# Will this change to a Trainium2 kernel pass its check?

The kernel runs 3 model parts in a row (gemma, jetmoe, whisper) on the 8 cores of one Trainium2 chip. It is written with Tile and Bass and kept as a source tree under src/, which a build step joins into one file. The check builds it, runs it in the instruction-level simulator with the race detector on, and compares the outputs with a reference. The source before the change passes.

## The change

~~~diff
--- a/src/common/order.py
+++ b/src/common/order.py
@@ -11,9 +11,6 @@
 def start_after(tc, what, earlier, reason="keep bulk loads out of the exchange's way"):
     data = mybir.DependencyInfo(mybir.DependencyClass.Sync, mybir.DependencyReason.DATA)
     tc.add_manual_dep(what, earlier.ins.name, data, reason=reason)
-def ignore(tc, later, earlier, reason):
-    for one in earlier:
-        tc.declare_no_dep(later.ins, one.ins, reason=reason)
 def hold(engine, tiles):
     engine.keepalive_nop([engine.lower_ap(tile[:]) for tile in tiles])
 def look_back(nc, tiles):
--- a/src/common/plan.py
+++ b/src/common/plan.py
@@ -44,7 +44,9 @@
     return {f"slot{i}": span for i, span in enumerate(spans)}
 _JETMOE = {
     "shared": _at(_GEMMA, "mixT", 0, 16896),
-    **_slots(("mixT", 16896, 1), ("w0", 0, 3), ("w1", 0, 1), ("work", 0, 2), ("wr", 0, 1), ("wd", 0, 3), ("h2", 0, 2)),
+    **_slots(
+        ("mixT", 16896, 1), ("w0", 0, 3), ("w1", 0, 1), ("work", 0, 2), ("wr", 0, 1), ("wd", 0, 3), ("h2", 0, 2)
+    ),
     "xT": _at(_GEMMA, "w1", 8192, 16384),
     "xrest": _at(_GEMMA, "mixT", 25088, 2048),
     "early": _at(_GEMMA, "work", 16384, 5504),
--- a/src/gemma/order_mlp.py
+++ b/src/gemma/order_mlp.py
@@ -44,24 +44,22 @@
         gate_up_wide(k, g, j, 3 * (g - 1) + j)
 def down_tile(k, t, hand_on, meanwhile=lambda: None):
     chunks, last = partial(k, t), t == NT - 1
+    run(chunks, 2)
+    if t > 1:
+        output_columns(k, t - 2)
     run(chunks, 1)
     if t > 1:
-        share(k, t - 2, "z")
-    run(chunks, 2)
+        hand_on(t - 2)
     meanwhile()
     run(chunks, 1)
-    if t > 1:
-        output_columns(k, t - 2)
-    if last:
+    if t:
         sum_parts(k, t - 1)
     run(chunks)
+    if t and not last:
+        share(k, t - 1, "z")
     send_parts(k, t)
     if last:
         share(k, t - 1, "z")
-    if t > 1:
-        hand_on(t - 2)
-    if t and not last:
-        sum_parts(k, t - 1)
 def end(k):
     k.ex_out.settle()
     k.map.free("keep", "mine", "part1", "parts")
--- a/src/whisper/self_attn.py
+++ b/src/whisper/self_attn.py
@@ -2,7 +2,7 @@
 from src.common.exchange import slots
 from src.common.matmul import accumulate, copy, product, turn_out
 from src.common.norms import divide_rows, exponentials, negative_max
-from src.common.types import ACT, ALU, BF16, DVE, P
+from src.common.types import ACT, ALU, DVE, P
 from src.whisper.config import CW, NK, QW, SCALE, T
 def project_qkv(k, n):
     if n == 0:
~~~

## Review

The change reorders down_tile in src/gemma/order_mlp.py, removes ignore from src/common/order.py, reflows a list in src/common/plan.py and drops an import in src/whisper/self_attn.py. What does order_mlp.py hold around down_tile before the change, and which functions does it import for share, sum_parts and send_parts?

~~~text
$ cat -n src/gemma/order_mlp.py | sed -n '1,80p'
1	from src.common.order import run
2	from src.gemma.config import NT
3	from src.gemma.down import output_columns, partial, send_parts, sum_parts
4	from src.gemma.loads import load_down, load_gate_up
5	from src.gemma.mlp import gate_up, gate_up_wide
6	from src.gemma.oproj import mlp_input, mlp_scale, residual, share
7	from src.gemma.plan import place_hidden
8	def first_units(k):
9	    place_hidden(k)
10	    s0, s1, s2, s3 = (mlp_scale(k, t) for t in range(NT))
11	    u0, u1, u2, u3 = (gate_up(k, t) for t in range(NT))
12	    run(u0, 1)
13	    share(k, 2, "x")
14	    mlp_input(k, 2)
15	    run(u0, 1)
16	    residual(k, 3)
17	    run(u0, 1)
18	    run(s0, 1)
19	    share(k, 3, "x")
20	    mlp_input(k, 3)
21	    run(u1, 1)
22	    run(s0)
23	    run(u0)
24	    run(u1, 1)
25	    run(s1, 1)
26	    run(u1, 1)
27	    run(s1)
28	    run(u1)
29	    run(u2, 3)
30	    run(s2, 1)
31	    k.ex.settle()
32	    load_gate_up(k, 2, None)
33	    load_down(k)
34	    run(u3, 1)
35	    run(s2)
36	    run(u2)
37	    run(s3, 1)
38	    run(u3, 2)
39	    run(s3)
40	    run(u3)
41	    k.map.free("w0")
42	def other_units(k, g):
43	    for j in range(3):
44	        gate_up_wide(k, g, j, 3 * (g - 1) + j)
45	def down_tile(k, t, hand_on, meanwhile=lambda: None):
46	    chunks, last = partial(k, t), t == NT - 1
47	    run(chunks, 1)
48	    if t > 1:
49	        share(k, t - 2, "z")
50	    run(chunks, 2)
51	    meanwhile()
52	    run(chunks, 1)
53	    if t > 1:
54	        output_columns(k, t - 2)
55	    if last:
56	        sum_parts(k, t - 1)
57	    run(chunks)
58	    send_parts(k, t)
59	    if last:
60	        share(k, t - 1, "z")
61	    if t > 1:
62	        hand_on(t - 2)
63	    if t and not last:
64	        sum_parts(k, t - 1)
65	def end(k):
66	    k.ex_out.settle()
67	    k.map.free("keep", "mine", "part1", "parts")
~~~

Lines 45 to 64 gave the old order: for t > 1, share z for t-2 after the first chunk, output_columns for t-2 after the fourth and hand_on after send_parts; sum_parts for t-1 last on tiles 1 and 2, but before the last chunk on tile 3. The imports at lines 3 and 6 lead to src/gemma/down.py and src/gemma/oproj.py. What do partial, send_parts, sum_parts and output_columns read, write, allocate and free in down.py?

~~~text
$ cat -n src/gemma/down.py | sed -n '1,80p'
1	from src.common.exchange import slots
2	from src.common.handover import store_on_root
3	from src.common.matmul import accumulate, copy, scaled_sum
4	from src.common.norms import square_sum
5	from src.common.types import ACT, ALU, DVE, N_CORES, P, SP, ts
6	from src.gemma.config import COLS, D, NF, ROOT_D
7	from src.gemma.oproj import scale
8	CHUNKS = [slice(at, min(at + 512, D)) for at in range(0, D, 512)]
9	def partial(k, t):
10	    nc, part = k.nc, k.part[t % 2]
11	    k.ex_out.release(part)
12	    flat = part[:].rearrange("p s c -> p (s c)")
13	    for n, cols in enumerate(CHUNKS):
14	        ps = k.map.bank("y2", [P, cols.stop - cols.start], turn=len(CHUNKS) * t + n)
15	        pairs = [(k.hid[i // 3][:, i % 3, ts(t, P)], k.w_down[i][:, cols]) for i in range(NF)]
16	        accumulate(nc, ps[:], pairs)
17	        copy(nc, (DVE, ACT)[n % 2], flat[:, cols], ps[:])
18	        yield
19	def send_parts(k, t):
20	    k.ex_out.everyone(k.parts[t % 2][:], k.part[t % 2][:], rearrange="R p S c -> S p R c").wait()
21	def sum_parts(k, t):
22	    nc, y = k.nc, k.map.bank("y2_sum", [P, COLS], turn=t)
23	    accumulate(nc, y[:], [(k.const.ident[:], k.parts[t % 2][:, r, :]) for r in range(N_CORES)])
24	    square_sum(nc, y[:], k.mine[t][:, 2:3], k.junk[:], ROOT_D)
25	    nc.vector.tensor_tensor(out=k.y2[t % 2][:], in0=y[:], in1=k.g_m2[:], op=ALU.mult)
26	def output_columns(k, t):
27	    own = k.x1[:, t, :]
28	    scaled_sum(k.nc, own, k.y2[t % 2][:], scale(k, t, "z"), own)
29	    k.ex_out.everyone(k.out_all[t][:], own, **slots(1)).wait()
30	def store(k, t):
31	    rows = k.out[P * t : P * t + P, :]
32	    store_on_root(k, {SP: [(rows, k.out_all[t][:].rearrange("p r c -> p (r c)"))]})
~~~

down.py shows sum_parts writing k.mine[t] column 2 and k.y2[t % 2], output_columns reading k.y2[t % 2] and scale(k, t, "z"), and send_parts writing k.parts[t % 2] from k.part[t % 2]. The hazards to follow are the reuse of y2, part, parts and the z buffers, and exchange waits. How do share and scale in oproj.py work?

~~~text
$ cat -n src/gemma/oproj.py | sed -n '1,80p'
1	from src.common.handover import Turned
2	from src.common.matmul import accumulate_in_steps, copy, scaled_sum
3	from src.common.norms import rsqrt_of_rows, share_as_row, square_sum
4	from src.common.spread import diagonal, sum_rows
5	from src.common.types import ALU, DVE, P
6	from src.gemma.config import COLS, EPS, ROOT_D
7	def share(k, t, n):
8	    i, block = "yxz".index(n), k.ex_out if n == "z" else k.ex
9	    row, landing = k.row[n][32 * t : 32 * t + 1, :], k.rows[n][32 * t : 32 * t + 8, :]
10	    k.last_row = share_as_row(k, block, "row_" + n, k.mine[t][:, i : i + 1], row, landing, t)
11	def output_projection(k, t):
12	    nc = k.nc
13	    y = k.map.bank("y", [P, COLS], turn=t)
14	    pairs = [(k.mixT[t][:, i // 2, i % 2, :], k.wo[:, i, :]) for i in range(16)]
15	    yield from accumulate_in_steps(nc, y[:], pairs, (7,))
16	    square_sum(nc, y[:], k.mine[t][:, 0:1], k.junk[:], ROOT_D)
17	    nc.vector.tensor_tensor(out=k.yg[t][:], in0=y[:], in1=k.g_a2[:], op=ALU.mult)
18	def scale(k, t, n):
19	    i, eight = 2 * "yxz".index(n), slice(32 * t, 32 * t + 8)
20	    out = k.r[t][:, i : i + 2]
21	    return rsqrt_of_rows(k, "sum_" + n, k.rows[n][eight, :], k.const.ones32[eight, 0:1], EPS, out, t)
22	def residual(k, t):
23	    r = scale(k, t, "y")
24	    scaled_sum(k.nc, k.x1[:, t, :], k.yg[t][:], r, k.xs[:, t, :])
25	    square_sum(k.nc, k.x1[:, t, :], k.mine[t][:, 1:2], k.junk[:], ROOT_D)
26	def mlp_input(k, t):
27	    x1 = k.x1[:, t, :]
28	    sources = [lambda j: x1[:, j:256:2], lambda j: x1[:, 256 + j :: 2]]
29	    landings = k.h_main[:, t].rearrange("p (R j) q -> p R j q", j=2), k.h_rest[:, t]
30	    k.last_x1T = Turned(k, k.ex, (k.gm, k.gr), "x1T", t).send(sources, k.x1T[t], landings)
31	def mlp_scale(k, t):
32	    diagonal(k, k.diag[:], scale(k, t, "x"))
33	    yield
34	    ps = k.map.bank("r2", [P, P])
35	    sum_rows(k, ps[:], k.diag[:])
36	    copy(k.nc, DVE, k.r2[:, t, :], ps[:])
~~~

oproj.py shows share using k.ex_out for z, and scale reading k.rows and writing k.r[t]. Who calls down_tile, hand_on, sum_parts, send_parts and output_columns, and does anything in src/ still use the removed function ignore?

~~~text
$ grep -rnE 'down_tile|order_mlp|hand_on|sum_parts|send_parts|output_columns|ignore|BF16.*self_attn|meanwhile|declare_no_dep' src
src/jetmoe/order.py:71:def share_tile(k, b, meanwhile=lambda: None):
src/jetmoe/order.py:74:    meanwhile()
src/jetmoe/order.py:120:def finish_batch(k, i, hand_on):
src/jetmoe/order.py:122:    hand_on(k, i)
src/whisper/columns.py:20:def project_columns(k, region, tiles, res, name, X, ST, waiting, meanwhile):
src/whisper/columns.py:37:    meanwhile()
src/whisper/columns.py:50:def o_projection(k, waiting, meanwhile):
src/whisper/columns.py:53:    k.x1f = project_columns(k, "residual", tiles, k.res1, "x1", k.X1, k.ST1, waiting, meanwhile)
src/whisper/columns.py:54:def co_projection(k, meanwhile):
src/whisper/columns.py:59:    k.x2f = project_columns(k, "residual2", tiles, k.res2, "x2", k.X2, k.ST2, lambda: None, meanwhile)
src/schedule.py:5:from src.gemma.down import output_columns, store as store_gemma, sum_parts
src/schedule.py:7:from src.gemma.order_mlp import down_tile, end as end_gemma, first_units, other_units
src/schedule.py:40:    def hand_on(t):
src/schedule.py:44:    down_tile(g, 0, hand_on)
src/schedule.py:45:    down_tile(g, 1, hand_on)
src/schedule.py:47:    down_tile(g, 2, hand_on)
src/schedule.py:49:    down_tile(g, 3, hand_on, lambda: fourth_part(j))
src/schedule.py:58:    output_columns(g, 2)
src/schedule.py:59:    hand_on(2)
src/schedule.py:62:    sum_parts(g, 3)
src/schedule.py:66:    output_columns(g, 3)
src/schedule.py:68:    share_tile(j, 2, lambda: hand_on(3))
src/schedule.py:81:    def hand_on(k, i):
src/schedule.py:95:        finish_batch(j, i, hand_on)
src/gemma/order_mlp.py:3:from src.gemma.down import output_columns, partial, send_parts, sum_parts
src/gemma/order_mlp.py:45:def down_tile(k, t, hand_on, meanwhile=lambda: None):
src/gemma/order_mlp.py:51:    meanwhile()
src/gemma/order_mlp.py:54:        output_columns(k, t - 2)
src/gemma/order_mlp.py:56:        sum_parts(k, t - 1)
src/gemma/order_mlp.py:58:    send_parts(k, t)
src/gemma/order_mlp.py:62:        hand_on(t - 2)
src/gemma/order_mlp.py:64:        sum_parts(k, t - 1)
src/gemma/down.py:19:def send_parts(k, t):
src/gemma/down.py:21:def sum_parts(k, t):
src/gemma/down.py:26:def output_columns(k, t):
src/common/order.py:14:def ignore(tc, later, earlier, reason):
src/common/order.py:16:        tc.declare_no_dep(later.ins, one.ins, reason=reason)
~~~

The grep over src/ shows ignore only at its definition. Is BF16 used anywhere in src/whisper/self_attn.py besides the import that the change drops?

~~~text
$ grep -rnE BF16 src/whisper
src/whisper/cross_attn.py:6:from src.common.types import ACT, ALU, BF16, DVE, F32, P
src/whisper/cross_attn.py:33:    pt = k.map.bank("cqT", [P, T], BF16)
src/whisper/cross_attn.py:63:    pp = k.map.bank("cross_pT", [P, 6, 120], BF16, turn=2 * j + g)
src/whisper/cross_kv.py:3:from src.common.types import ACT, ALU, BF16, DVE, P, ts
src/whisper/cross_kv.py:8:        pt = k.map.bank(k.mem_banks, [P, 5, P], BF16, turn=half)
src/whisper/prologue.py:6:from src.common.types import ACT, ALU, AX, BF16, DVE, P, PE
src/whisper/prologue.py:50:    pt = k.map.bank("x_own", [80, 2, T], BF16)
src/whisper/self_attn.py:5:from src.common.types import ACT, ALU, BF16, DVE, P
src/whisper/layer_norm.py:3:from src.common.types import ACT, ALU, BF16, DVE, F32, P
src/whisper/layer_norm.py:21:    pt = k.map.bank("hT", [P, 6, T], BF16)
src/whisper/layer_norm.py:22:    pt2 = k.map.bank("hT", [P, 4, T], BF16, turn=1)
~~~

BF16 stands in self_attn.py only in the import on line 5, so both removals touch no other line. How does src/schedule.py define hand_on and order the down_tile calls?

~~~text
$ cat -n src/schedule.py | sed -n '1,80p'
1	from src.common.handover import in_place, to_everyone
2	from src.common.order import Warm
3	from src.gemma.config import NT
4	from src.gemma.order_attention import attention_half
5	from src.gemma.down import output_columns, store as store_gemma, sum_parts
6	from src.gemma.oproj import share
7	from src.gemma.order_mlp import down_tile, end as end_gemma, first_units, other_units
8	from src.gemma.plan import place_output
9	from src.jetmoe.combine import store
10	from src.jetmoe.config import BATCHES, D as D_JETMOE, ONCE, OWN, RING, TB, batch_columns
11	from src.jetmoe.dispatch import input_columns
12	from src.jetmoe.loads import load_gates
13	from src.jetmoe.order import (
14	    begin_loads, begin_start, end, fall_back, feed, finish_batch, first_part, fourth_part, last_tile, projections, rows,
15	    registers, scale_tile, second_part, share_tile, start_rows, take_tile, third_part,
16	)
17	from src.jetmoe.plan import place_gates, place_x as place_x_jetmoe
18	from src.whisper.config import D as D_WHISPER
19	from src.whisper.loads import load_first, load_qkv
20	from src.whisper.order import (
21	    before_x, cross_half, early_units, first_norm, first_residual, late_keys, mlp_half as whisper_mlp, queries,
22	    self_attention,
23	)
24	from src.whisper.plan import open_exchange, place_first, place_late, place_middle, place_small, place_x
25	def gemma(g, j):
26	    attention_half(g)
27	    place_gates(j)
28	    load_gates(j)
29	    first_units(g)
30	    begin_loads(j)
31	    feed(j, 4)
32	    other_units(g, 1)
33	    g.map.free("w1")
34	    feed(j, 5)
35	    other_units(g, 2)
36	def gemma_to_jetmoe(g, j):
37	    place_x_jetmoe(j)
38	    place_output(g, j.x_main, j.x_rest)
39	    j.x = in_place(g.out_all, D_JETMOE)
40	    def hand_on(t):
41	        input_columns(j, g.ex_out, t, g.x1[:, t, :])
42	    first_part(j)
43	    feed(j, 8)
44	    down_tile(g, 0, hand_on)
45	    down_tile(g, 1, hand_on)
46	    second_part(j)
47	    down_tile(g, 2, hand_on)
48	    third_part(j)
49	    down_tile(g, 3, hand_on, lambda: fourth_part(j))
50	    g.map.free("wd", "hid")
51	    g.ex_out.release(g.part[0])
52	    g.map.free("part0")
53	    begin_start(j)
54	    take_tile(j, 0)
55	    scale_tile(j, 0)
56	    share_tile(j, 0)
57	    take_tile(j, 1)
58	    output_columns(g, 2)
59	    hand_on(2)
60	    scale_tile(j, 1)
61	    registers(j)
62	    sum_parts(g, 3)
63	    share_tile(j, 1, lambda: share(g, 3, "z"))
64	    take_tile(j, 2)
65	    j.warm(5, 0)
66	    output_columns(g, 3)
67	    scale_tile(j, 2)
68	    share_tile(j, 2, lambda: hand_on(3))
69	    last_tile(j)
70	    for t in range(NT):
71	        store_gemma(g, t)
72	    end_gemma(g)
73	def jetmoe(g, j, w):
74	    g.map.free("rows")
75	    fall_back(j)
76	    j.map.free("keep", "temp")
77	    feed(j, RING + ONCE)
78	    place_x(w)
79	    projections(j, w.x_landing)
80	def jetmoe_to_whisper(j, w):
~~~

Lines 40 to 49 show hand_on calling input_columns with g.ex_out and g.x1[:, t, :], first_part of jetmoe before tile 0, second_part before tile 2, third_part before tile 3, and fourth_part as the meanwhile of tile 3. With down_tile reordered, the order of exchanges on ex_out changes. How does src/common/exchange.py assign semaphores and counts, and what does wait do?

~~~text
$ cat -n src/common/exchange.py | sed -n '1,80p'
1	import concourse.bass as bass
2	from concourse.kernels.custom_comms import collective
3	from src.common.topology import Topology
4	from src.common.types import ALL, ALU, POOL, as_ap
5	RING = 42
6	EVERY_PAIR = 16
7	def _dims(n):
8	    return " ".join("abcd"[:n])
9	def slots(n):
10	    return dict(repeat=f"R p {_dims(n)} -> S p R {_dims(n)}")
11	def stacked(n):
12	    return dict(repeat=f"R p {_dims(n)} -> S (R p) {_dims(n)}")
13	def dealt(n):
14	    return dict(rearrange=f"R (S p) {_dims(n)} -> S (R p) {_dims(n)}")
15	class Arrival:
16	    def __init__(self, block, slot, count, landing):
17	        self.block, self.slot, self.count, self.landing = block, slot, count, landing
18	    def wait(self):
19	        self.block.cc.wait_inc(self.slot, self.count, acquire=self.landing)
20	class Exchange:
21	    STREAMS = 4
22	    def __init__(self, tc):
23	        self.tc, self.nc = tc, tc.nc
24	        self.topology = Topology(tc)
25	        self.opened = 0
26	    def open(self, outs, sends, lanes, ledger=False):
27	        block = Block(self, f"stream{self.opened % self.STREAMS}", outs, sends, lanes, ledger, first=not self.opened)
28	        self.opened += 1
29	        return block
30	    def sum_to_owners(self, parts, mine):
31	        collective(self.tc, "ReduceScatter", ALU.add, ALL, ins=[parts], outs=[mine])
32	class Block:
33	    def __init__(self, net, stream, outs, sends, lanes, ledger, first):
34	        self.net, self.nc, self.ledger = net, net.nc, ledger
35	        n = RING if first else sends + lanes
36	        self.block = net.tc.collective(
37	            replica_groups=ALL, shared_outs=[as_ap(o) for o in outs], sems=n, stream=stream
38	        )
39	        self.cc = self.block.__enter__()
40	        slots = list(self.cc.sems)[n - sends - lanes :]
41	        self.arrivals, self.lanes = slots[:sends], slots[sends:]
42	        self.unread = []
43	        self.unread_by_root = []
44	    @property
45	    def last_send(self):
46	        return self.cc.last_trigger
47	    def _sent(self):
48	        if self.block is not None:
49	            self.block.__exit__(None, None, None)
50	            self.block = None
51	    def _lane(self):
52	        if self.ledger:
53	            return self.lanes[0]
54	        lane = self.lanes.pop(0)
55	        self.lanes.append(lane)
56	        while any(u[0] is lane for u in self.unread):
57	            self._settle_oldest()
58	        return lane
59	    def everyone(self, dst, src, tracked=False, **pattern):
60	        slot, how = self.arrivals.pop(0), {}
61	        if not tracked:
62	            lane = how["local_sem"] = self._lane()
63	            self.unread.append((lane, self.nc.gpsimd.remote_dma_broadcast_local_sem_inc, [src]))
64	        count = self.cc.remote_dma_broadcast_einops(dst, src, remote_sem=slot, **how, **pattern)
65	        self._sent()
66	        return Arrival(self, slot, count, [dst])
67	    def both(self, piece):
68	        return self.swap(lambda parity: [(flip, [piece(parity)]) for flip in (1, 0)])
69	    def swap(self, moves):
70	        slot, lane, topology = self.arrivals.pop(0), self._lane(), self.net.topology
71	        for arm, rank in topology.arms(POOL):
72	            chosen, transfers = moves(rank % 2), []
73	            for n, (flip, pieces) in enumerate(chosen):
74	                peer = topology.peer(arm, rank ^ flip).pa
75	                to = [([src], [bass.Dst(dst, rid=peer.rid, pnc=peer.pnc, write_sem=slot.sem)]) for dst, src in pieces]
76	                mask = topology.share(arm, rank ^ flip, n, len(chosen))
77	                copy = dict(pieces=to, alu_op=bass.HOSTGEN_ALU_COPY)
78	                transfers.append(bass.RemoteDMATransfer(dma_engine_mask=mask, **copy))
79	            self.cc.remote_dma_fused(transfers, local_sem=lane)
80	        every = [piece for parity in range(2) for _, pieces in moves(parity) for piece in pieces]
~~~

Lines 47 to 66 show that everyone(), unless tracked, takes a lane and, without a ledger, settles older sends while that lane is in unread; it then calls _sent, which leaves the collective block if it is still open. The release, settle and remaining parts are still to be seen. What do release, settle and _settle_oldest do, and what counts do they wait for?

~~~text
$ cat -n src/common/exchange.py | sed -n '80,150p'
80	        every = [piece for parity in range(2) for _, pieces in moves(parity) for piece in pieces]
81	        self._sent()
82	        self.unread.append((lane, EVERY_PAIR, [src for _, src in every]))
83	        return Arrival(self, slot, EVERY_PAIR, [dst for dst, _ in every])
84	    def root(self, place, src, landing, tracked=False, settle=False):
85	        slot, lane, topology = self.arrivals.pop(0), None if tracked else self._lane(), self.net.topology
86	        self.unread_by_root += [] if tracked else [(lane, src)]
87	        for arm, rank in topology.arms(POOL):
88	            if not rank:
89	                self.cc.wait_inc(slot, topology.root_increments, acquire=landing)
90	                continue
91	            root, mask = topology.peer(arm, 0).pa, topology.engines(arm, 0)
92	            how = {} if tracked else {"local_sem": lane}
93	            self.cc.remote_dma(
94	                place(rank), src, remote_sem=slot, pid=root.pnc, routing_id=root.rid, dma_engine_mask=mask, **how
95	            )
96	            for sent_on, source in self.unread_by_root if settle else ():
97	                self.cc.wait_inc(sent_on, mask.bit_count(), acquire_for_writing=[source])
98	        self._sent()
99	    def _settle_oldest(self):
100	        lane, count, sources = self.unread.pop(0)
101	        self.cc.wait_inc(lane, count, acquire_for_writing=sources, block_collective=True)
102	    def release(self, tile):
103	        name = tile[:].tensor.name
104	        while any(src.tensor.name == name for u in self.unread for src in u[2]):
105	            self._settle_oldest()
106	    def settle(self):
107	        if self.ledger:
108	            total, sources = sum(u[1] for u in self.unread), [src for u in self.unread for src in u[2]]
109	            self.unread = [(self.lanes[0], total, sources)]
110	        while self.unread:
111	            self._settle_oldest()
~~~

Lines 99 to 105 show release settling unread sends from the oldest until none reads the named tensor; lines 51 to 58 show _lane, without a ledger, settling until its lane is absent from unread. Arrival slots are taken in order, one per send. How do share_as_row and rsqrt_of_rows in norms.py use their banks and wait?

~~~text
$ cat -n src/common/norms.py | sed -n '1,50p'
1	from src.common.exchange import slots, stacked
2	from src.common.matmul import copy, product
3	from src.common.types import ACT, AF, ALU, AX
4	def square_sum(nc, values, total, junk, scale=1.0):
5	    return nc.scalar.activation(out=junk, in_=values, func=AF.Square, scale=scale, accum_out=total)
6	def rsqrt(k, out, value):
7	    p, n = value.shape
8	    power = k.const.minus_half[0:p]
9	    if n > 1:
10	        power = power.to_broadcast([p, n])
11	    return k.nc.gpsimd.tensor_tensor(out=out, in0=value, in1=power, op=ALU.pow)
12	def rsqrt_by_exp(nc, out, value, **bias):
13	    nc.scalar.activation(out=out, in_=value, func=AF.Ln, scale=1.0, **bias)
14	    nc.scalar.activation(out=out, in_=out, func=AF.Exp, scale=-0.5)
15	def share_as_row(k, block, bank, column, row, landing, turn=0):
16	    ps = k.map.bank(bank, [1, column.shape[0]], turn=turn)
17	    product(k.nc, ps[:], column, k.const.ident32[:])
18	    copied = copy(k.nc, ACT, row, ps[:])
19	    block.everyone(landing, row, **stacked(1)).wait()
20	    return copied
21	def rsqrt_of_rows(k, bank, rows, ones, eps, out, turn=0):
22	    ps = k.map.bank(bank, [rows.shape[1], 1], turn=turn)
23	    product(k.nc, ps[:], rows, ones)
24	    k.nc.vector.tensor_scalar_add(out[:, 0:1], ps[:], eps)
25	    rsqrt(k, out[:, 1:2], out[:, 0:1])
26	    return out[:, 1:2]
27	def share_sums(k, block, bank, raw, width, scratch, landing):
28	    nc, n = k.nc, raw.shape[2]
29	    gram, (st, junk) = k.map.bank(bank, [n, n + 1]), scratch
30	    for m in range(2):
31	        fl = dict(stop=m == 1, skip_group_check=True)
32	        nc.tensor.matmul(gram[:, 0:n], lhsT=raw[:, m, :], rhs=raw[:, m, :], start=m == 0, **fl)
33	        ones = k.const.ones[0 : raw.shape[0], 0:1]
34	        nc.tensor.matmul(gram[:, n : n + 1], lhsT=raw[:, m, :], rhs=ones, start=False, **fl)
35	    nc.vector.scalar_tensor_tensor(
36	        out=junk[:], in0=gram[:, 0:n], scalar=1.0 / width, in1=k.const.ident32[:n, :n], op0=ALU.mult, op1=ALU.mult,
37	        accum_out=st[:, 1:2],
38	    )
39	    nc.vector.tensor_scalar_mul(st[:, 0:1], gram[:, n : n + 1], -1.0 / width)
40	    block.everyone(landing[:], st[:], **slots(1)).wait()
41	def sum_of_shares(k, shares, st):
42	    total = shares[:].rearrange("t r c -> t c r")
43	    k.nc.vector.tensor_reduce(out=st[:, 0:2], in_=total, axis=AX, op=ALU.add)
44	    return st, st[:, 0:1]
45	def variance(nc, st, eps):
46	    nmean, ex2, mean, var = (st[:, n : n + 1] for n in range(4))
47	    nc.vector.tensor_scalar(out=mean, in0=nmean, scalar1=-1.0, scalar2=None, op0=ALU.mult)
48	    nc.vector.scalar_tensor_tensor(out=var, in0=nmean, scalar=mean, in1=ex2, op0=ALU.mult, op1=ALU.add)
49	    nc.vector.tensor_scalar(out=var, in0=var, scalar1=0.0, scalar2=eps, op0=ALU.max, op1=ALU.add)
50	    return var
~~~

norms.py lines 6 to 26 show share_as_row and rsqrt_of_rows each reading their bank back, share_as_row calling wait() on its arrival, and rsqrt_of_rows taking the power on gpsimd through rsqrt. Whether the wait stands on the engine that triggers the sends bears on the reuse of parts. Where does lib/concourse define wait_inc and the trigger order?

~~~text
$ grep -rnE 'def wait_inc|block_collective|last_trigger|acquire_for_writing' lib/concourse
(library or docs, not printed)
~~~

The grep leads to wait_inc in lib/concourse/tile.py. Reuse of parts by other cores can be ordered by a Pool instruction that depends on the z rows. What exactly does wait_inc order, and what does it leave open?

~~~text
$ cat -n lib/concourse/tile.py | sed -n '603,682p'
(library or docs, not printed)
~~~

What do lines 727 to 806 make wait_inc do for acquire, for acquire_for_writing and for later sends of the same block?

~~~text
$ cat -n lib/concourse/tile.py | sed -n '727,806p'
(library or docs, not printed)
~~~

tile.py lines 607 to 681 and 727 to 806 showed that sends and executed waits of one block keep program order on Pool, while a wait without block_collective on one of the block's own semaphores executes nothing itself; later accesses to the landing on this core are held until the arrivals are in, and certain other instructions are held as well. Parts reuse is then ordered by the out send, which needs the z rows, ahead of send_parts. The question now is whether the check confirms that the moved exchanges keep every order.

## Verdict

1. down_tile now sums tile t-1 and shares its z row before send_parts(t) for t=1, 2; output_columns and hand_on come earlier. The removed ignore has no caller in the grep results, and BF16 no other use in self_attn.py; the plan edit is layout.
2. Parts reuse weighs most: send_parts(2) overwrites parts[0] on peers. An Arrival's plain wait executes nothing on Pool, but out 0 needs scaled_sum, hence z 0 of all cores, which follows their sum_parts(0). The block's token keeps out 0 ahead of send_parts(2), before and now; likewise out 1 ahead of send_parts(3). Closed.
3. y2[0]: sum_parts(2) follows output_columns(0); y2[1]: sum_parts(3) follows output_columns(1). Each z share follows its sum and precedes its scale. Closed.
4. Lanes: _lane settles before reuse (exchange.py 56-57). part is released before rewriting (down.py 11). Closed.
5. Deadlock: no send was seen to need a later one, and the order is one on all cores. Likely passes.

Forecast: passes.

## The check

~~~text
tile_stack_gemma_jetmoe_whisper.py: 50 modules, 3295 lines
Relative error of output 0 in the simulator: 7.934e-03
Relative error of output 1 in the simulator: 8.977e-03
Relative error of output 2 in the simulator: 1.011e-02
1 passed
~~~

## What the pass rests on

The check passed with errors of 7.934e-03, 8.977e-03 and 1.011e-02, which does not say which guard carried it. The z rows, the token and likely the order on PE all separate tiles t and t+2. What happens when neighbouring tiles instead land in the same parts buffer?

The choice parts[t % 2] keeps neighbouring tiles in different landings, so send_parts(t) meets the reads of a sum two tiles back, which the z rows and the out send order across cores. With t // 2, tiles 0 and 1 share parts[0]. A core's send_parts(1) follows its own sum_parts(0) and share, but nothing that it received shows that a peer has finished sum_parts(0). Its remote write to that peer's parts[0] is then unordered with the peer's matmul reads, which should be a data race.

~~~diff
--- a/src/gemma/down.py
+++ b/src/gemma/down.py
@@ -17,10 +17,10 @@
         copy(nc, (DVE, ACT)[n % 2], flat[:, cols], ps[:])
         yield
 def send_parts(k, t):
-    k.ex_out.everyone(k.parts[t % 2][:], k.part[t % 2][:], rearrange="R p S c -> S p R c").wait()
+    k.ex_out.everyone(k.parts[t // 2][:], k.part[t % 2][:], rearrange="R p S c -> S p R c").wait()
 def sum_parts(k, t):
     nc, y = k.nc, k.map.bank("y2_sum", [P, COLS], turn=t)
-    accumulate(nc, y[:], [(k.const.ident[:], k.parts[t % 2][:, r, :]) for r in range(N_CORES)])
+    accumulate(nc, y[:], [(k.const.ident[:], k.parts[t // 2][:, r, :]) for r in range(N_CORES)])
     square_sum(nc, y[:], k.mine[t][:, 2:3], k.junk[:], ROOT_D)
     nc.vector.tensor_tensor(out=k.y2[t % 2][:], in0=y[:], in1=k.g_m2[:], op=ALU.mult)
 def output_columns(k, t):
~~~

Data race: the race detector likely reports a RaceCondition between a peer's remote write of parts0 or parts1 and the matmul reads of sum_parts on the receiving core; the build itself likely succeeds.

~~~text
tile_stack_gemma_jetmoe_whisper.py: 50 modules, 3295 lines
E   concourse.bass_interp.WorkerRaceCondition: Worker process crashed during simulation: 1 (exit code 1), 2 (exit code 1), 3 (exit code 1), 4 (exit code 1), 5 (exit code 1), 6 (exit code 1), 7 (exit code 1), 8 (exit code 1)
E   Worker 1 raised bass_rust.RaceCondition: Multi-core race on gemma_parts0_2687: prior op issued by core 0, current op issued by core 5 (detected on core 0)
E   WRITE(gemma_parts0_2687) without proper synchronization with prior op READ(gemma_parts0_2687) which is core 0 PE instruction #2264, but this WRITE is only synchronized with core 0 PE instructions through #2180.
E   Prior Instruction I-3528 :  PE Matmult out=[dt.float32@gemma_y2_sum_101_3522_set:[[288, 128], [1, 288]]] in=[dt.bfloat16@gemma_parts0_2687_set+1440:[[2304, 128], [1, 288]], dt.bfloat16@all_ident_350_set:[[128, 128], [1, 128]]] start_tensor_calc=False stop_tensor_calc=False tile_size=(128, 128) tile_position=(0, 0) ldweights=False  layer=timed_kernel
E   Current Instruction I-3549 :  PL RemoteDMABroadcastHostgenTriggerAnt wait:S[DVE_88]>=187 out=[dt.bfloat16@gemma_parts0_2687_set:[[2304, 128], [1, 2304]]] in=[dt.bfloat16@gemma_part1_2686_set:[[2304, 128], [1, 2304]]] contiguous_bytes=576 remote_sem=128 remote_sem_name=collective_2_88 local_sem_update=SyncUpdate(sync_type='semaphore', id=148, ant_name='collective_22_88', update_mode='sem-add-imm', update_value=16, update_reg=None) src_stride_d=576 src_stride_i=262144 src_stride_j=0 dst_stride_s=576 dst_stride_i=262144 dst_stride_j=0 dim_i=128 dim_j=1 dst_shared=False cce=0 cce_dtype=0 replica_group_size=8 port_peer_only=False  layer=timed_kernel
E   Prior READ AP: PhysicalAccessPattern(ap=[[2304, 128], [1, 288]], offset=1440, dtype=dt.bfloat16, dynamic_ap_info=None, memref='gemma_parts0_2687', memsetref='gemma_parts0_2687_set', shape_register=None, bass_ap=None)
E   Current WRITE AP: PhysicalAccessPattern(ap=[[2304, 128], [1, 288]], offset=1440, dtype=dt.bfloat16, dynamic_ap_info=None, memref='gemma_parts0_2687', memsetref='gemma_parts0_2687_set', shape_register=None, bass_ap=None)
E   Shadow view of prior READ:1469
E   Shadow view of current WRITE:1469
E   Prior Instruction Traceback:
E     File "test_sim_stack_gemma_jetmoe_whisper.py", line 1161, in test_tile_stack_gemma_jetmoe_whisper
E       _rtest()
E     File "test_sim_stack_gemma_jetmoe_whisper.py", line 867, in test_tile_stack_gemma_jetmoe_whisper
E       _ret = tile_stack_gemma_jetmoe_whisper_kernel(tc, ins, outs)
E     File "src/main.py:17, in tile_stack_gemma_jetmoe_whisper_kernel
E       schedule__run_program(*layers)
E     File "src/schedule.py:116, in schedule__run_program
E       schedule__gemma_to_jetmoe(g, j)
E     File "src/schedule.py:45, in schedule__gemma_to_jetmoe
E       gemma_order_mlp__down_tile(g, 1, hand_on)
E     File "src/gemma/order_mlp.py:56, in gemma_order_mlp__down_tile
E       gemma_down__sum_parts(k, t - 1)
E     File "src/gemma/down.py:23, in gemma_down__sum_parts
E       common_matmul__accumulate(nc, y[:], [(k.const.ident[:], k.parts[t // 2][:, r, :]) for r in range(common_types__N_CORES)])
E     File "src/common/matmul.py:4, in common_matmul__accumulate
E       mm = nc.tensor.matmul(out, lhsT, rhs, start=first and i == 0, stop=last and i == len(pairs) - 1)
E   Current Instruction Traceback:
E     File "test_sim_stack_gemma_jetmoe_whisper.py", line 1161, in test_tile_stack_gemma_jetmoe_whisper
E       _rtest()
E     File "test_sim_stack_gemma_jetmoe_whisper.py", line 867, in test_tile_stack_gemma_jetmoe_whisper
E       _ret = tile_stack_gemma_jetmoe_whisper_kernel(tc, ins, outs)
E     File "src/main.py:17, in tile_stack_gemma_jetmoe_whisper_kernel
E       schedule__run_program(*layers)
E     File "src/schedule.py:116, in schedule__run_program
E       schedule__gemma_to_jetmoe(g, j)
E     File "src/schedule.py:45, in schedule__gemma_to_jetmoe
E       gemma_order_mlp__down_tile(g, 1, hand_on)
E     File "src/gemma/order_mlp.py:60, in gemma_order_mlp__down_tile
E       gemma_down__send_parts(k, t)
E     File "src/gemma/down.py:20, in gemma_down__send_parts
...
E       trigger = self.tc.nc.gpsimd.remote_dma_broadcast_einops(
E     File "concourse/bass.py", line 830, in remote_dma_broadcast_einops
E   (The other workers' errors are in this exception's `raised`, and on stderr.)
1 failed
~~~

## Why

In src/gemma/down.py, parts[t % 2] gives neighbouring tiles different landings, and the changed kernel passed. With t // 2, tiles 0 and 1 shared parts0 and the run ended in RaceCondition: core 5's send_parts(1) write was synchronized with core 0's PE instructions only through #2180, while a sum_parts(0) read on core 0 was #2264. That run bears out the buffer choice. For tile 2, which takes parts[0] again, output_columns(0) stands ahead of send_parts(2) in the changed down_tile; its send needs the z rows, and each core's z row follows its own sum_parts(0). The runs do not isolate that guard.

Alternating parts buffers held in the source before the change and in the changed kernel, whereas sharing parts0 between tiles 0 and 1 in the changed kernel raced.

Read before the verdict: src/gemma/order_mlp.py:1-80, src/gemma/down.py:1-80, src/gemma/oproj.py:1-80, src/schedule.py:1-80, src/common/exchange.py:1-80, src/common/exchange.py:80-150, src/common/norms.py:1-50, lib/concourse/tile.py:603-682, lib/concourse/tile.py:727-806.
